# Will this change to a Trainium2 kernel pass its check?

The kernel runs 3 model parts in a row (ast, sdxl, stablelm) on the 8 cores of one Trainium2 chip. It is written with Tile and Bass and kept as a source tree under src/, which a build step joins into one file. The check builds it, runs it in the instruction-level simulator with the race detector on, and compares the outputs with a reference. The source before the change passes.

## The change

~~~diff
--- a/src/ast/attention.py
+++ b/src/ast/attention.py
@@ -3,10 +3,12 @@
 from src.common.mlp import Norm, share
 from src.common.qkv import GROUPS, Split, kqv
 from src.common.residual import project
-def qkv(k, p, i, x, pieces, filler):
+def qkv(k, p, i, x, pieces, filler, after_share=None):
     cols = p.cols
-    norm = Norm(CHUNKS, EPS, lambda c: cols.get(("g_a", i), c), lambda c: cols.get(("b_a", i), c), on_act=2, groups=GROUPS)
-    share(k, p, norm, x, pieces, filler, buffer=p.hTq)
+    g, b = (lambda c, key=key: p.early.get((key, i), c) for key in ("g_a", "b_a"))
+    share(k, p, Norm(CHUNKS, EPS, g, b, on_act=2, groups=GROUPS), x, pieces, filler, buffer=p.hTq)
+    if after_share:
+        after_share()
     k.warm(5, k.arena.banks[5])
     for tally, mark in p.h_ready:
         tally.wait(k.nc.tensor, mark)
@@ -17,7 +19,7 @@
     k.loaded(f"b_o{i}", nc.vector)
     m = k.dve.tick(nc.vector.tensor_tensor(p.xb[:, :WIDTH], p.x[:, :WIDTH], p.wide_of("b_o", i), op=ALU.add))
     tally, mark = p.got["mix"]
-    k.stream.window((60, 61)[i], (tally, mark))
+    k.stream.window((40, 38)[i], (tally, mark))
     tally.wait(nc.tensor, mark)
     return project(k, p, f"ast{i}_o", p.mix_in, CHUNKS, PIECES, k.arena.banks[0:2], m)
 
--- a/src/ast/layer.py
+++ b/src/ast/layer.py
@@ -5,27 +5,35 @@
 from src.common.consts import clear_qk, zero_row
 from src.common.dims import CORES, OWN
 from src.sdxl import memory
-def run(k, p, warm, constants, sdxl):
+def run(k, p, warm, more_loads, stages, sdxl):
     nc = k.nc
-    clear_qk(k, p.Q, p.K, p.V)
     loaded = k.loaded("x", nc.vector)
     pieces = [(0, 384, *loaded), (384, WIDTH, *loaded)]
-    k.warm(14, k.arena.banks[5])
-    p.cols.turn(k.arena.banks[0])
+    k.warm(8, k.arena.banks[5])
+    p.early.turn(k.arena.banks[0])
+    def first_steps():
+        p.cols.turn(k.arena.banks[6])
+        clear_qk(k, p.Q, p.K, p.V)
+        p.x_mark = k.dve.tick(nc.vector.tensor_copy(p.x[:, :WIDTH], p.x_in[:]))
     for i in range(LAYERS):
         x = p.x_in if i == 0 else p.x
         p.ones = zero_row(k, p.Q) if i else 0
-        qkv(k, p, i, x, pieces, warm)
         if i == 0:
-            p.x_mark = k.dve.tick(nc.vector.tensor_copy(p.x[:, :WIDTH], p.x_in[:]))
+            qkv(k, p, i, x, pieces, warm, first_steps)
+        else:
+            qkv(k, p, i, x, pieces, lambda: (memory.turn(k, sdxl), k.warm(5, k.arena.banks[5])))
         v_bias = lambda u, i=i: p.cols.by_layer("b_v", i, u // 2)
-        attend(k, p, HEADS, window=(31, 31)[i], before=constants if i == 1 else None, v_bias=v_bias)
+        attend(k, p, HEADS, window=(31, 31)[i], v_bias=v_bias)
         if i == 0:
-            p.more_loads()
+            more_loads()
         pieces = out(k, p, i)
         if i == 1:
             sdxl.load_wide(k, ("b_o",))
-        pieces = mlp(k, p, i, pieces, i == LAYERS - 1, warm, (lambda: memory.send(k, sdxl)) if i == 1 else None)
+        if i == 0:
+            pieces = mlp(k, p, i, pieces, False, warm)
+        else:
+            between = {4 * (n + 1): stage for n, stage in enumerate(stages)}
+            pieces = mlp(k, p, i, pieces, True, lambda: memory.keys_values(k, sdxl), lambda: memory.send(k, sdxl), between)
     return pieces
 def gather(k, p, y0_all):
     k.dve.wait(k.nc.gpsimd, p.x_mark)
--- a/src/ast/mlp.py
+++ b/src/ast/mlp.py
@@ -1,7 +1,7 @@
 from src.ast.config import CHUNKS, EPS, OWN_BLOCKS, PIECES
 from src.common.dims import ALU, OWN
 from src.common.mlp import Mlp, Norm, biased, hidden, share
-def mlp(k, p, i, pieces, last, filler, after_share=None):
+def mlp(k, p, i, pieces, last, filler, after_share=None, between={}):
     cols = p.cols
     norm = Norm(CHUNKS, EPS, lambda c: cols.get(("g_m", i), c), lambda c: cols.get(("b_m", i), c), on_act=2, groups=(((0,), None), ((1,), "pair")))
     c = Mlp(
@@ -19,7 +19,7 @@
     if after_share:
         after_share()
     xb_mark = biased(k, p, c)
-    hidden(k, p, c)
+    hidden(k, p, c, between)
     sibling(k, p, i)
     return own(k, p, i, xb_mark, p.y0 if last else p.x)
 def product(k, p, i, group, bank, at, cols, stop):
--- a/src/ast/plan.py
+++ b/src/ast/plan.py
@@ -5,15 +5,19 @@
 from src.common.dims import BF16, DIE, F32, HEAD, OWN, P, UNIT
 from src.common.stream import Entry, Side, rows
 from src.common.tally import Slot
-COLUMN_KEYS = ("g_a", "b_a", "g_m", "b_m", "b_up")
+EARLY_KEYS = ("g_a", "b_a")
+COLUMN_KEYS = ("g_m", "b_m", "b_up")
 WIDE_KEYS = ("b_o", "b_down")
 OWN_HEADS = HEADS.units * HEAD
+def early_columns(k):
+    parts = [(key, k.ins[f"ast_{key}"].rearrange("l n -> (l n)")) for key in EARLY_KEYS]
+    return Columns(k, "ast_early", KEPT + KEPT_PLAN["cols"][0], parts, SHARED + SHARED_PLAN["scratch"][0])
 def columns(k):
     parts = [(key, k.ins[f"ast_{key}"].rearrange("l n -> (l n)")) for key in COLUMN_KEYS]
     b_k, b_q, b_v = (k.ins[f"ast_b_{key}"] for key in "kqv")
     parts.append(("b_kq", [(0, 0, b_k[:, 0:P]), (2, 0, b_k[:, P:]), (2, HEAD, b_q[:, :HEAD]), (4, 0, b_q[:, HEAD:])]))
     parts.append(("b_v", [(0, 0, b_v[:, 0:P]), (2, 0, b_v[:, P:]), (2, HEAD, b_v[:, :HEAD])]))
-    return Columns(k, "ast", KEPT + KEPT_PLAN["cols"][0], parts, SHARED + SHARED_PLAN["scratch"][0])
+    return Columns(k, "ast", KEPT + KEPT_PLAN["cols"][0] + 96, parts, SHARED + SHARED_PLAN["scratch"][0] + 256)
 def weights(k):
     out = []
     for i in range(LAYERS):
@@ -47,7 +51,7 @@
         self.part = a.shared("ast_part", [OWN, WIDTH], BF16)
         self.sums_in = a.shared("ast_sums", [OWN, WIDTH], BF16)
         self.got = {}
-        self.cols = columns(k)
+        self.early, self.cols = early_columns(k), columns(k)
     def wide_of(self, key, layer, cols=WIDTH):
         return self.wide[:, WIDE_KEYS.index(key) * 2 + layer, :cols]
     def load_wide(self, k, i, keys=WIDE_KEYS):
--- a/src/common/consts.py
+++ b/src/common/consts.py
@@ -1,4 +1,4 @@
-from src.common.dims import ACTF, ALU, BF16, F32, P
+from src.common.dims import ACTF, ALU, BF16, F32, HEAD, P
 def identity(k):
     nc, ident = k.nc, k.ident
     m = k.pool.tick(nc.gpsimd.memset(ident[:], 1.0))
@@ -57,7 +57,7 @@
     nc = k.nc
     k.dve.tick(nc.vector.memset(Q[64:P], 0.0))
     k.dve.tick(nc.vector.memset(K[64:P], 0.0))
-    k.dve.tick(nc.vector.memset(V[:, 0], 1.0))
+    k.dve.tick(nc.vector.memset(V[:, 0, :, :, HEAD:], 1.0))
     k.dve.wait(nc.scalar, k.dve.at)
     k.act.tick(nc.scalar.activation(K[64:65], K[64:65], ACTF.Copy, scale=0.0, bias=1.0))
 def zero_row(k, Q):
--- a/src/common/mlp.py
+++ b/src/common/mlp.py
@@ -33,7 +33,7 @@
 def biased(k, p, c):
     k.loaded(c.wide[0], k.nc.vector)
     return k.dve.tick(k.nc.vector.tensor_tensor(p.xb[:, : c.width], p.x[:, : c.width], c.wide[1], op=ALU.add))
-def hidden(k, p, c):
+def hidden(k, p, c, between={}):
     nc, banks = k.nc, k.arena.banks
     unit = 0
     k.warm(5, banks[5])
@@ -49,6 +49,8 @@
         n = len(slots)
         cols = slice(slots[0] * OWN, (slots[-1] + 1) * OWN)
         for m in range(c.blocks):
+            if unit in between:
+                between[unit]()
             out = p.hid[:, m, cols]
             for i, name in enumerate(names):
                 bank = banks[(len(names) * unit + i) % 6]
--- a/src/schedule.py
+++ b/src/schedule.py
@@ -22,10 +22,11 @@
     a = ast_plan.Plan(k)
     s = sdxl_plan.Plan(k, a)
     q = lm_plan.Plan(k, s)
-    with section(k, "ast"):
+    with section(k, "ast_sdxl", apart=(y0_all,), late=lambda: hand_over(k, y0_all, "y0", ranks=(0,))):
         k.stream.add(stream_order(k, a, s, q))
+        k.stream.window(9)
+        a.early.load(nc.scalar)
         a.cols.load(nc.scalar)
-        k.stream.window(17)
         q.load_table(k)
         k.start_warm()
         identity(k)
@@ -33,23 +34,16 @@
         memory.constants(k, s)
         def warm():
             k.warm(10, k.arena.banks[5])
-        def constants():
-            memory.turn(k, s)
-            s.cols.turn(k.arena.banks[5])
-            lm_plan.constants(k, q, *k.arena.banks[4:6])
-            memory.keys_values(k, s)
         def more_loads():
             s.cols.load(nc.sync)
             q.cols.load(nc.sync)
             q.load_angles(k)
-        a.more_loads = more_loads
-        pieces = ast.run(k, a, warm, constants, s)
-    with section(k, "sdxl_attention", apart=(y0_all,), late=lambda: hand_over(k, y0_all, "y0", ranks=(0,))):
-        pieces = sdxl.attention(k, s, a.y0, pieces, a.x_mark, lambda: ast.gather(k, a, y0_all))
+        stages = [lambda: s.cols.turn(k.arena.banks[6]), *lm_plan.constants(k, q, *k.arena.banks[6:8])]
+        pieces = ast.run(k, a, warm, more_loads, stages, s)
+        sdxl.attention(k, s, a.y0, pieces, a.x_mark, lambda: ast.gather(k, a, y0_all))
     store(tc, outs[0], y0_all)
-    with section(k, "sdxl"):
-        pieces = sdxl.rest(k, s, pieces, lambda: lm.clear(k, q))
-    with section(k, "lm_norm", apart=(y1_all,), late=lambda: hand_over(k, y1_all, "y1", ranks=(0,), eng=nc.sync)):
+    with section(k, "sdxl_lm", apart=(y1_all,), late=lambda: hand_over(k, y1_all, "y1", ranks=(0,), eng=nc.sync)):
+        pieces = sdxl.rest(k, s, a.y0, lambda: lm.clear(k, q))
         lm.norm(k, q, pieces)
         sdxl.gather(k, s, y1_all)
     store(tc, outs[1], y1_all)
--- a/src/sdxl/layer.py
+++ b/src/sdxl/layer.py
@@ -12,11 +12,10 @@
     qkv(k, p, y0, pieces)
     gather()
     attend(k, p, HEADS, window=39, before=lambda: memory.spread_values(k, p), gelu=False)
+def rest(k, p, y0, after_share):
     p.load_wide(k, ("b_co", "b_down"))
     memory.clear_q2(k, p)
-    return out(k, p, y0)
-def rest(k, p, pieces, after_share):
-    return mlp(k, p, cross(k, p, pieces), after_share)
+    return mlp(k, p, cross(k, p, out(k, p, y0)), after_share)
 def gather(k, p, y1_all):
     k.dve.wait(k.nc.gpsimd, p.x_mark)
     k.exchange.send("y1", lambda me, to: [(p.y1[:, :], y1_all[me * OWN : (me + 1) * OWN, :])] if to == 0 else [])
--- a/src/sdxl/plan.py
+++ b/src/sdxl/plan.py
@@ -57,7 +57,7 @@
         return self.wide[:, WIDE_KEYS.index(key), :]
     def columns(self, k):
         parts = [(key, k.ins[f"sdxl_{key}"][:]) for key in COLUMN_KEYS]
-        return Columns(k, "sdxl", KEPT + KEPT_PLAN["cols"][0] + 480, parts, SHARED + SHARED_PLAN["scratch"][0] + 256)
+        return Columns(k, "sdxl", KEPT + KEPT_PLAN["cols"][0] + 480, parts, SHARED + SHARED_PLAN["scratch"][0] + 512)
     def memory_items(self, k):
         return [
             Side("mem", lambda: k.side("mem", self.mem[:], k.ins["sdxl_mem"][:, :]), 4096),
--- a/src/sdxl/self_attention.py
+++ b/src/sdxl/self_attention.py
@@ -29,7 +29,7 @@
     k.dve.tick(nc.vector.tensor_tensor(p.xb[:, :WRAP], y0[:, :], bias[:, :WRAP], op=ALU.add))
     m = k.dve.tick(nc.vector.tensor_tensor(p.xb[:, WRAP:], y0[:, : WIDTH - WRAP], bias[:, WRAP:], op=ALU.add))
     tally, mark = p.got["mix"]
-    k.stream.window(39, (tally, mark))
+    k.stream.window(52, (tally, mark))
     tally.wait(nc.tensor, mark)
     ex.sent("y0").wait(nc.vector, ex.sent("y0").at)
     return project(k, p, "sdxl_o", p.mix_in, CHUNKS, PIECES, k.arena.banks[0:4], m)
--- a/src/stablelm/plan.py
+++ b/src/stablelm/plan.py
@@ -44,12 +44,12 @@
         self.y = a.shared("lm_y", [P, 3, OWN_COLS], BF16)
         self.nmb, self.recs = a.kept("nmb", [P, 4, 4], BF16, tag="lm_nmb"), sdxl.maxima[2]
         self.rows = [k.nc.dram_tensor(f"y2_{t}", [n, WIDTH], BF16) for t, (_, n) in enumerate(BLOCKS)]
-        scratch = SHARED + SHARED_PLAN["scratch"][0] + 768
+        scratch = SHARED + SHARED_PLAN["scratch"][0] + 1024
         self.angles = a.put("lm_angles", [P, 2, 3, ROTARY], BF16, scratch)
         self.anglesT = a.put("lm_anglesT", [32, 2, POSITIONS], BF16, scratch + 192)
     def columns(self, k):
         parts = [(key, k.ins[f"stablelm_{key}"][:]) for key in COLUMN_KEYS]
-        return Columns(k, "lm", KEPT + KEPT_PLAN["cols"][0] + 832, parts, SHARED + SHARED_PLAN["scratch"][0] + 512)
+        return Columns(k, "lm", KEPT + KEPT_PLAN["cols"][0] + 832, parts, SHARED + SHARED_PLAN["scratch"][0] + 768)
     def load_angles(self, k):
         queue = k.nc.sync
         for i, key in enumerate(("cos", "sin")):
@@ -62,38 +62,37 @@
         k.loads["lm_table"].tick(k.nc.gpsimd.dma_start(out=self.tables[:], in_=table[:]), 16)
 def constants(k, p, bank_a, bank_b):
     nc, pool = k.nc, nc_pool(k)
-    p.cols.turn(bank_a)
-    first = p.cols.first["b_a"]
-    p.shift_mark = k.dve.tick(nc.vector.tensor_copy(p.shift[:], p.cols.cols[:, first : first + CHUNKS]))
-    k.loaded("lm_angles", nc.tensor)
-    k.loaded("lm_table", nc.tensor)
-    for i in range(2):
-        bank = bank_b
-        bank.claim(nc.tensor)
-        out = bank.ap.bitcast(BF16)
+    def columns():
+        p.cols.turn(bank_b)
+        first = p.cols.first["b_a"]
+        p.shift_mark = k.dve.tick(nc.vector.tensor_copy(p.shift[:], p.cols.cols[:, first : first + CHUNKS]))
+        k.dve.wait(nc.vector, k.dve.tick(nc.vector.memset(p.anglesT[:], 1.0)))
+        pool(lambda: nc.gpsimd.memset(p.masks[:], 0.0))
+        for i, sign in ((0, 1), (1, -1)):
+            pool(
+                lambda: nc.gpsimd.affine_select(
+                    out=p.masks[:, i], in_=p.masks[:, i], pattern=[[-sign, P]], compare_op=ALU.is_ge, fill=NEVER, base=0, channel_multiplier=sign
+                )
+            )
+    def turn(i):
+        k.loaded("lm_angles", nc.tensor)
+        bank_a.claim(nc.tensor)
+        out = bank_a.ap.bitcast(BF16)
         for c in range(3):
             n = min(P, POSITIONS - c * P)
             ins = nc.tensor.transpose(out[:ROTARY, c * P : c * P + n], p.angles[:n, i, c, :], k.ident[:n, :n])
         k.pe.wait(nc.vector, k.pe.tick(ins))
-        if i == 0:
-            m = k.dve.tick(nc.vector.memset(p.anglesT[:], 1.0))
-            k.dve.wait(nc.vector, m)
-        m = k.dve.tick(nc.vector.tensor_copy(p.anglesT[:ROTARY, i, :], out[:ROTARY, :POSITIONS]))
-        bank.give(k.dve)
-        k.dve.wait(nc.tensor, m)
-        bank = bank_a
-        bank.claim(nc.tensor)
-        ins = nc.tensor.matmul(bank.ap[:, :POSITIONS], lhsT=p.tables[:32, P:], rhs=p.anglesT[:, i, :], start=True, stop=True)
+        p.turned_mark = k.dve.tick(nc.vector.tensor_copy(p.anglesT[:ROTARY, i, :], out[:ROTARY, :POSITIONS]))
+        bank_a.give(k.dve)
+    def spread(i):
+        k.loaded("lm_table", nc.tensor)
+        k.dve.wait(nc.tensor, p.turned_mark)
+        bank_b.claim(nc.tensor)
+        ins = nc.tensor.matmul(bank_b.ap[:, :POSITIONS], lhsT=p.tables[:32, P:], rhs=p.anglesT[:, i, :], start=True, stop=True)
         k.pe.wait(nc.vector, k.pe.tick(ins))
-        k.dve.tick(nc.vector.tensor_copy((p.cos, p.sin)[i][:, :POSITIONS], bank.ap[:, :POSITIONS]))
-        bank.give(k.dve)
-    pool(lambda: nc.gpsimd.memset(p.masks[:], 0.0))
-    for i, sign in ((0, 1), (1, -1)):
-        pool(
-            lambda: nc.gpsimd.affine_select(
-                out=p.masks[:, i], in_=p.masks[:, i], pattern=[[-sign, P]], compare_op=ALU.is_ge, fill=NEVER, base=0, channel_multiplier=sign
-            )
-        )
+        k.dve.tick(nc.vector.tensor_copy((p.cos, p.sin)[i][:, :POSITIONS], bank_b.ap[:, :POSITIONS]))
+        bank_b.give(k.dve)
+    return [columns, lambda: turn(0), lambda: (spread(0), turn(1)), lambda: spread(1)]
 def nc_pool(k):
     def run(emit):
         k.pool.wait(k.nc.gpsimd, k.pool.at)
~~~

## Review

The change moves AST column loads, scratch offsets, section boundaries, stream windows and the stablelm constants. The first question is where the section, the scratch, the cols and the window names are set.

~~~text
$ grep -rnE 'scratch|"cols"|def section|def window|\.window\(|Columns\(|def hand_over|more_loads|KEPT_PLAN =|SHARED_PLAN =' src
src/sdxl/self_attention.py:32:    k.stream.window(39, (tally, mark))
src/sdxl/mlp.py:35:    k.stream.window(9, (k.pe, k.pe.at))
src/sdxl/mlp.py:71:    k.stream.window(9, *got.values())
src/sdxl/plan.py:60:        return Columns(k, "sdxl", KEPT + KEPT_PLAN["cols"][0] + 480, parts, SHARED + SHARED_PLAN["scratch"][0] + 256)
src/sdxl/cross_attention.py:111:    k.stream.window(52)
src/schedule.py:28:        k.stream.window(17)
src/schedule.py:41:        def more_loads():
src/schedule.py:45:        a.more_loads = more_loads
src/common/section.py:6:def section(k, name, apart=(), also=(), late=lambda: None):
src/common/section.py:19:def hand_over(k, tensor, name, ranks=range(CORES), eng=None):
src/common/arena.py:5:KEPT_PLAN = dict(
src/common/arena.py:34:SHARED_PLAN = dict(
src/common/arena.py:45:    scratch=(30336, 2304),
src/common/stream.py:43:    def window(self, kilobytes, *after):
src/common/mlp.py:48:            k.stream.window(c.windows[got], (tally, mark))
src/common/attend.py:6:    k.stream.window(window, p.got["v"])
src/ast/layer.py:24:            p.more_loads()
src/ast/plan.py:16:    return Columns(k, "ast", KEPT + KEPT_PLAN["cols"][0], parts, SHARED + SHARED_PLAN["scratch"][0])
src/ast/attention.py:20:    k.stream.window((60, 61)[i], (tally, mark))
src/stablelm/inputs.py:19:    k.stream.window(40, *p.got["lm_h"])
src/stablelm/plan.py:47:        scratch = SHARED + SHARED_PLAN["scratch"][0] + 768
src/stablelm/plan.py:48:        self.angles = a.put("lm_angles", [P, 2, 3, ROTARY], BF16, scratch)
src/stablelm/plan.py:49:        self.anglesT = a.put("lm_anglesT", [32, 2, POSITIONS], BF16, scratch + 192)
src/stablelm/plan.py:52:        return Columns(k, "lm", KEPT + KEPT_PLAN["cols"][0] + 832, parts, SHARED + SHARED_PLAN["scratch"][0] + 512)
~~~

The grep showed the scratch at offset 30336 with 2304 bytes in src/common/arena.py line 45, and Columns and lm_angles placed at scratch offsets. The question is what else lies near those offsets in KEPT_PLAN and SHARED_PLAN.

~~~text
$ cat -n src/common/arena.py | sed -n '1,80p'
1	from src.common.dims import BANK, BF16, F32, P
2	from src.common.tally import Slot
3	RING = 91 * 1024
4	KEPT = RING
5	KEPT_PLAN = dict(
6	    ident=(0, 256),
7	    cols=(256, 1024),
8	    wide=(1280, 9216),
9	    x=(10496, 5120),
10	    xb=(15616, 5120),
11	    xn=(20736, 2560),
12	    hT=(23296, 1920),
13	    mix_in=(25216, 1920),
14	    stats=(27136, 192),
15	    small=(27328, 64),
16	    nm2=(27392, 64),
17	    nmb=(27456, 64),
18	    recs=(27520, 64),
19	    onehot=(27584, 1024),
20	    nmc=(28608, 64),
21	    nmcT=(28672, 1152),
22	    kvc=(29824, 832),
23	    lm_tables=(30656, 512),
24	    lm_cos=(31168, 672),
25	    lm_sin=(31840, 672),
26	    lm_masks=(32512, 512),
27	    idle=(33024, 1024),
28	    lm_shift=(34048, 32),
29	    lm_bias=(34080, 32),
30	    token=(34112, 64),
31	)
32	KEPT_BYTES = 34176
33	SHARED = KEPT + KEPT_BYTES
34	SHARED_PLAN = dict(
35	    Q=(0, 3840),
36	    K=(3840, 7680),
37	    V=(11520, 3968),
38	    PT0=(15488, 4608),
39	    PT1=(20096, 4608),
40	    mixT=(24704, 2304),
41	    mixn0=(27008, 384),
42	    mixn1=(27392, 384),
43	    ast_hTq=(49920, 4608),
44	    sdxl_hTq=(57600, 7680),
45	    scratch=(30336, 2304),
46	    KTc=(33280, 2560),
47	    Vs=(27776, 2560),
48	    Vc=(35840, 3840),
49	    mem=(57600, 4096),
50	    memT=(61696, 4096),
51	    q2=(7680, 3840),
52	    PTc=(39680, 3840),
53	    mix_tok=(27904, 2560),
54	    hT_all=(49920, 7680),
55	    sdxl_part=(21760, 7680),
56	    ast_hT=(39680, 2304),
57	    ast_hid=(41984, 4608),
58	    ast_part=(46592, 1536),
59	    ast_sums=(48128, 1536),
60	    sums_in=(39680, 10240),
61	    hid=(57600, 7680),
62	    act0=(65280, 768),
63	    act1=(66048, 768),
64	    lm_hT=(0, 7680),
65	    lm_xres=(12288, 1536),
66	    lm_mix_all=(13824, 10240),
67	    lm_q=(24064, 1344),
68	    lm_k=(25408, 1344),
69	    lm_t0=(26752, 1344),
70	    lm_t1=(28096, 1344),
71	    lm_spun0=(29440, 1344),
72	    lm_spun1=(30784, 1344),
73	    lm_Q=(32128, 2688),
74	    lm_K=(34816, 2688),
75	    lm_PT0=(37504, 1920),
76	    lm_PT1=(39424, 1920),
77	    lm_V=(41344, 1600),
78	    lm_mix=(42944, 1536),
79	    lm_mixT=(44480, 1280),
80	    lm_vT=(45760, 1344),
~~~

KTc starts at 33280. Open hazards are the scratch end, the stage counts and the V memset. The question is how hidden counts unit and where the filler runs in share.

~~~text
$ cat -n src/common/mlp.py | sed -n '1,80p'
1	from src.common.dims import ACTF, ALU, OWN, P
2	from src.common.norm import layer_norm
3	class Norm:
4	    def __init__(self, chunks, eps, gain, shift, on_act, groups, lands_on=(), **layer_norm):
5	        self.chunks, self.eps, self.gain, self.shift, self.on_act = chunks, eps, gain, shift, on_act
6	        self.groups, self.lands_on, self.layer_norm = groups, lands_on, layer_norm
7	class Mlp:
8	    def __init__(self, layer, chunks, blocks, gated, bias, wide, norm, entry, windows):
9	        self.layer, self.chunks, self.blocks, self.gated = layer, chunks, blocks, gated
10	        self.bias, self.wide, self.groups, self.norm, self.entry, self.windows = bias, wide, norm.groups, norm, entry, windows
11	        self.width = chunks * P
12	def share(k, p, c, x, pieces, filler=None, buffer=None, blocks=None):
13	    nc, ex = k.nc, k.exchange
14	    sources = [(x[:, a:z], tally, mark) for a, z, tally, mark in pieces]
15	    buffer = p.hT_all if buffer is None else buffer
16	    out, sent = buffer[:, 0], ex.sent(c.groups[-1][1])
17	    for eng in (nc.vector, nc.scalar):
18	        sent.wait(eng, sent.at)
19	        if p.h_pair_read:
20	            p.h_pair_read[0].wait(eng, p.h_pair_read[1])
21	    p.h_ready = layer_norm(k, x, sources, c.eps, blocks or c.chunks, c.gain, c.shift, k.arena.banks[6:8], c.on_act, out=out, filler=filler, **c.layer_norm)
22	    for tally, mark in p.h_ready:
23	        tally.wait(nc.gpsimd, mark)
24	    if c.lands_on:
25	        ex.drain(*c.lands_on)
26	    src = out.rearrange("p c n -> p (c n)")
27	    names = {s: name for slots, name in c.groups for s in slots if s}
28	    to_slot = lambda me, to: [(src, buffer[:, me ^ to].rearrange("p c n -> p (c n)"))]
29	    ex.send(c.groups[-1][1], to_slot, distances=list(names), ends=lambda d: names[d])
30	    for slots, name in c.groups:
31	        if name:
32	            p.got[name] = ex.got(name, len([s for s in slots if s]))
33	def biased(k, p, c):
34	    k.loaded(c.wide[0], k.nc.vector)
35	    return k.dve.tick(k.nc.vector.tensor_tensor(p.xb[:, : c.width], p.x[:, : c.width], c.wide[1], op=ALU.add))
36	def hidden(k, p, c):
37	    nc, banks = k.nc, k.arena.banks
38	    unit = 0
39	    k.warm(5, banks[5])
40	    names = ("gate", "up") if c.gated else ("up",)
41	    for tally, mark in p.h_ready:
42	        tally.wait(nc.tensor, mark)
43	    for slots, got in c.groups:
44	        if got:
45	            tally, mark = p.got[got]
46	            tally.wait(nc.tensor, mark)
47	        if c.windows.get(got):
48	            k.stream.window(c.windows[got], (tally, mark))
49	        n = len(slots)
50	        cols = slice(slots[0] * OWN, (slots[-1] + 1) * OWN)
51	        for m in range(c.blocks):
52	            out = p.hid[:, m, cols]
53	            for i, name in enumerate(names):
54	                bank = banks[(len(names) * unit + i) % 6]
55	                entry, block, last = c.entry(name, m)
56	                w = k.stream.use(entry)
57	                bank.claim(nc.tensor)
58	                for j in range(c.chunks):
59	                    ins = nc.tensor.matmul(
60	                        bank.ap[:, : n * OWN].rearrange("p (r n) -> p r n", r=n),
61	                        lhsT=w[:, j, block * P : (block + 1) * P],
62	                        rhs=p.hT_all[:, slots[0] : slots[-1] + 1, j, :],
63	                        start=j == 0,
64	                        stop=j == c.chunks - 1,
65	                    )
66	                mark = k.pe.tick(ins)
67	                if last and slots is c.groups[-1][0]:
68	                    k.stream.release(entry, mark)
69	                bias, src = c.bias(name, m), bank.ap[:, : n * OWN]
70	                if i == 0:
71	                    act = p.acts[unit % 2] if c.gated else None
72	                    k.pe.wait(nc.scalar, mark)
73	                    if c.gated:
74	                        act.claim(nc.scalar)
75	                    a = k.act.tick(nc.scalar.activation(act.ap[:, : n * OWN] if c.gated else out, src, ACTF.Gelu_apprx_tanh, bias=bias))
76	                    bank.give(k.act)
77	                else:
78	                    k.pe.wait(nc.vector, mark)
79	                    k.act.wait(nc.vector, a)
80	                    k.dve.tick(nc.vector.scalar_tensor_tensor(out, src, bias, act.ap[:, : n * OWN], ALU.add, ALU.mult))
~~~

hidden runs the stage whose key is the current unit before that block, in each group. Whether each stage is reached depends on the AST block count. The question here is which banks memory.turn, keys_values and send use, which tiles they write, and what they wait for.

~~~text
$ cat -n src/sdxl/memory.py | sed -n '1,80p'
1	from src.common.dims import BF16, HEAD, P
2	from src.sdxl.config import MEM, MEM_CHUNKS, OWN_KV
3	def constants(k, p):
4	    nc = k.nc
5	    def pool(emit):
6	        k.pool.wait(nc.gpsimd, k.pool.at)
7	        k.pool.tick(emit())
8	    pool(lambda: nc.gpsimd.memset(p.Vc[:, :, HEAD], 1.0))
9	    pool(lambda: nc.gpsimd.memset(p.nmcT[:], 0.0))
10	    pool(lambda: nc.gpsimd.tensor_copy(p.onehot[:], k.ident[:, 0:4].unsqueeze(2).to_broadcast([P, 4, P])))
11	def clear_q2(k, p):
12	    nc = k.nc
13	    k.pe.wait(nc.gpsimd, k.pe.at)
14	    for side, rows in ((0, slice(HEAD, P)), (1, slice(0, HEAD))):
15	        k.pool.wait(nc.gpsimd, k.pool.at)
16	        k.pool.tick(nc.gpsimd.memset(p.q2[rows, :, side, :], 0.0))
17	def turn(k, p):
18	    nc, banks = k.nc, k.arena.banks
19	    k.loaded("mem", nc.tensor)
20	    for h in range(2):
21	        bank = banks[4 + h]
22	        bank.claim(nc.tensor)
23	        out = bank.ap.bitcast(BF16)
24	        for j in range(8):
25	            c = 8 * h + j
26	            ins = nc.tensor.transpose(out[:, j * P : (j + 1) * P], p.mem[:, c * P : (c + 1) * P], k.ident[:])
27	        k.pe.wait(nc.scalar, k.pe.tick(ins))
28	        dst = p.memT[:, 8 * h : 8 * h + 8, :]
29	        k.act.tick(nc.scalar.copy(dst, out.rearrange("p (c m) -> p c m", c=8)))
30	        bank.give(k.act)
31	    p.memT_mark = k.act.at
32	def keys_values(k, p):
33	    keys(k, p)
34	    values(k, p)
35	def keys(k, p):
36	    nc, bank = k.nc, k.arena.banks[4]
37	    w = k.stream.use("sdxl_ck")
38	    k.act.wait(nc.tensor, p.memT_mark)
39	    bank.claim(nc.tensor)
40	    for rows, col in ((P, 0), (OWN_KV - P, P)):
41	        for c in range(MEM_CHUNKS):
42	            ins = nc.tensor.matmul(
43	                bank.ap[:rows, col : col + MEM], lhsT=w[:, c, col : col + rows], rhs=p.memT[:, c, :], start=c == 0, stop=c == MEM_CHUNKS - 1
44	            )
45	    m = k.pe.tick(ins)
46	    k.stream.release("sdxl_ck", m)
47	    k.pe.wait(nc.scalar, m)
48	    k.act.tick(nc.scalar.copy(p.k_own[:, 0, :], bank.ap[:, :MEM]))
49	    k.act.tick(nc.scalar.copy(p.k_own[: OWN_KV - P, 1, :], bank.ap[: OWN_KV - P, MEM : 2 * MEM]))
50	    bank.give(k.act)
51	def values(k, p):
52	    nc, bank = k.nc, k.arena.banks[5]
53	    w = k.stream.use("sdxl_cv")
54	    bank.claim(nc.tensor)
55	    for c in range(MEM_CHUNKS):
56	        ins = nc.tensor.matmul(bank.ap[:, :OWN_KV], lhsT=p.memT[:, c, :], rhs=w[:, c, :], start=c == 0, stop=c == MEM_CHUNKS - 1)
57	    m = k.pe.tick(ins)
58	    k.stream.release("sdxl_cv", m)
59	    k.pe.wait(nc.scalar, m)
60	    k.act.tick(nc.scalar.copy(p.v_own[:], bank.ap[:, :OWN_KV]))
61	    bank.give(k.act)
62	    p.v_own_mark = k.act.at
63	def send(k, p):
64	    k.act.wait(k.nc.gpsimd, p.v_own_mark)
65	    k.exchange.send("memory", lambda me, to: key_moves(p, me) + value_moves(p, me))
66	    p.got["memory"] = k.exchange.got("memory", 8)
67	def cuts(start, count, *steps):
68	    edges = {0, count}
69	    for origin, step in steps:
70	        edges |= {e for e in range(1, count) if (start + e - origin) % step == 0}
71	    edges = sorted(edges)
72	    return [(a, b - a) for a, b in zip(edges, edges[1:])]
73	def key_moves(p, me):
74	    out, first = [], OWN_KV * me
75	    for s, n in cuts(first, OWN_KV, (0, P), (first, P)):
76	        g = first + s
77	        out.append((p.k_own[s % P : s % P + n, s // P, :], p.KTc[g % P : g % P + n, g // P, :]))
78	    return out
79	def value_moves(p, me):
80	    return [(p.v_own[:], p.Vs[:, OWN_KV * me : OWN_KV * (me + 1)])]
~~~

memory.py showed keys and values reading memT, which starts at 61696 and overlaps sdxl_hTq (arena.py 44 and 50). Peers also write sdxl_hTq, and keys_values now comes after the layer 1 mix. The question is what the SDXL share waits for before that buffer is sent.

~~~text
$ cat -n src/sdxl/self_attention.py | sed -n '1,40p'
1	from src.common.dims import ALU
2	from src.common.mlp import Norm, share
3	from src.common.qkv import GROUPS, Split, kqv
4	from src.common.residual import project
5	from src.sdxl.config import CHUNKS, EPS, HEADS, PIECES, WIDTH
6	WRAP = 768
7	def qkv(k, p, y0, pieces):
8	    cols = p.cols
9	    norm = Norm(
10	        CHUNKS,
11	        EPS,
12	        lambda c: cols.get("g_a", c),
13	        lambda c: cols.get("b_a", c),
14	        on_act=3,
15	        groups=GROUPS,
16	        targets=lambda b: [b, b + 6] if b < 4 else [b],
17	    )
18	    pieces = pieces + [(0, WIDTH - WRAP, *pieces[-1][2:])]
19	    share(k, p, norm, y0, pieces, lambda: k.warm(10, k.arena.banks[5]), buffer=p.hTq, blocks=WRAP // 128)
20	    k.warm(5, k.arena.banks[5])
21	    for tally, mark in p.h_ready:
22	        tally.wait(k.nc.tensor, mark)
23	    kqv(k, p, Split("sdxl", HEADS, CHUNKS))
24	def out(k, p, y0):
25	    nc, ex = k.nc, k.exchange
26	    bias = p.wide_of("b_o")
27	    k.loaded("sdxl_b_o", nc.vector)
28	    k.dve.wait(nc.vector, p.x_mark)
29	    k.dve.tick(nc.vector.tensor_tensor(p.xb[:, :WRAP], y0[:, :], bias[:, :WRAP], op=ALU.add))
30	    m = k.dve.tick(nc.vector.tensor_tensor(p.xb[:, WRAP:], y0[:, : WIDTH - WRAP], bias[:, WRAP:], op=ALU.add))
31	    tally, mark = p.got["mix"]
32	    k.stream.window(39, (tally, mark))
33	    tally.wait(nc.tensor, mark)
34	    ex.sent("y0").wait(nc.vector, ex.sent("y0").at)
35	    return project(k, p, "sdxl_o", p.mix_in, CHUNKS, PIECES, k.arena.banks[0:4], m)
~~~

The SDXL share names no lands_on there, and slots 2 and 3 of sdxl_hTq start at 57600 plus 2 times 1920, just below memT at 61696. The question is what the AST mlp of layer 1 exchanges, in which order against the filler, and where its block count comes from.

~~~text
$ cat -n src/ast/mlp.py | sed -n '1,60p'
1	from src.ast.config import CHUNKS, EPS, OWN_BLOCKS, PIECES
2	from src.common.dims import ALU, OWN
3	from src.common.mlp import Mlp, Norm, biased, hidden, share
4	def mlp(k, p, i, pieces, last, filler, after_share=None):
5	    cols = p.cols
6	    norm = Norm(CHUNKS, EPS, lambda c: cols.get(("g_m", i), c), lambda c: cols.get(("b_m", i), c), on_act=2, groups=(((0,), None), ((1,), "pair")))
7	    c = Mlp(
8	        f"ast{i}",
9	        CHUNKS,
10	        OWN_BLOCKS,
11	        gated=False,
12	        bias=lambda name, m: cols.get(("b_up", i), m),
13	        wide=(f"b_down{i}", p.wide_of("b_down", i)),
14	        norm=norm,
15	        entry=lambda name, m: (f"ast{i}_up{m // CHUNKS}", m % CHUNKS, m % CHUNKS == CHUNKS - 1),
16	        windows={},
17	    )
18	    share(k, p, norm, p.x, pieces, filler)
19	    if after_share:
20	        after_share()
21	    xb_mark = biased(k, p, c)
22	    hidden(k, p, c)
23	    sibling(k, p, i)
24	    return own(k, p, i, xb_mark, p.y0 if last else p.x)
25	def product(k, p, i, group, bank, at, cols, stop):
26	    for m in range(OWN_BLOCKS):
27	        w = k.stream.use(f"ast{i}_down{m // CHUNKS}")
28	        lhsT = p.hid[:, m, group * OWN : (group + 1) * OWN]
29	        ins = k.nc.tensor.matmul(bank.ap[:OWN, :cols], lhsT=lhsT, rhs=w[:, m % CHUNKS, at : at + cols], start=m == 0, stop=stop and m == OWN_BLOCKS - 1)
30	    return ins
31	def sibling(k, p, i):
32	    nc, ex = k.nc, k.exchange
33	    ex.sent("sum").wait(nc.vector, ex.sent("sum").at)
34	    for (_, _, at, cols), bank in zip(PIECES, k.arena.banks[0:2]):
35	        bank.claim(nc.tensor)
36	        k.pe.wait(nc.vector, k.pe.tick(product(k, p, i, 1, bank, at, cols, True)))
37	        k.dve.tick(nc.vector.tensor_copy(p.part[:, at : at + cols], bank.ap[:OWN, :cols]))
38	        bank.give(k.dve)
39	    k.dve.wait(nc.gpsimd, k.dve.at)
40	    ex.send("sum", lambda me, to: [(p.part[:], p.sums_in[:])], distances=(1,))
41	    p.got["sum"] = ex.got("sum", 1)
42	def own(k, p, i, xb_mark, x):
43	    nc, out = k.nc, []
44	    banks = k.arena.banks[2:4]
45	    for (_, _, at, cols), bank in zip(PIECES, banks):
46	        bank.claim(nc.tensor)
47	        ins = product(k, p, i, 0, bank, at, cols, False)
48	    m = k.pe.tick(ins)
49	    for j in range(2):
50	        k.stream.release(f"ast{i}_down{j}", m)
51	    tally, mark = p.got["sum"]
52	    tally.wait(nc.tensor, mark)
53	    for (_, _, at, cols), bank in zip(PIECES, banks):
54	        part = slice(at, at + cols)
55	        ins = nc.tensor.matmul(bank.ap[:OWN, :cols], lhsT=k.ident[:OWN, :OWN], rhs=p.sums_in[:, part], start=False, stop=True)
56	        k.pe.wait(nc.vector, k.pe.tick(ins))
57	        k.dve.wait(nc.vector, xb_mark)
58	        m = k.dve.tick(nc.vector.tensor_tensor(x[:, part], bank.ap[:OWN, :cols], p.xb[:, part], op=ALU.add))
59	        bank.give(k.dve)
60	        out.append((at, at + cols, k.dve, m))
~~~

Layer 1 exchanges pair in share and sum with distance 1 in sibling, so neither reaches the peers at distances 2 and 3; hidden gets its count from OWN_BLOCKS. The question is whether src/common/exchange.py adds a handshake before a peer writes hTq slots 2 and 3, which memT overlaps.

~~~text
$ cat -n src/common/exchange.py | sed -n '1,80p'
1	from concourse import bass
2	from src.common.chip import ARMS, ENGINES, FAR, NEAR, place_of, rank_of
3	from src.common.dims import CORES, DIE
4	from src.common.tally import Tally
5	PORTS = 32
6	class Exchange:
7	    def __init__(self, k):
8	        self.k, self.nc = k, k.nc
9	        self.arrivals, self.departures = {}, {}
10	        self.engines = {}
11	    def arrived(self, name):
12	        if name not in self.arrivals:
13	            self.arrivals[name] = Tally(self.k.tc, f"arrived_{name}")
14	        return self.arrivals[name]
15	    def sent(self, name):
16	        if name not in self.departures:
17	            self.departures[name] = Tally(self.k.tc, f"sent_{name}")
18	        return self.departures[name]
19	    def send(self, name, plan, distances=range(CORES), ends=None):
20	        ends = ends or (lambda d: name)
21	        near_only = all(d < DIE for d in distances)
22	        for d in distances:
23	            self.arrived(ends(d))
24	            self.engines[ends(d)] = 2 * ENGINES if near_only else ENGINES
25	        counts, idle = set(), []
26	        for arm in self.nc.gpsimd.switch_core_id(n=ARMS):
27	            me = rank_of(arm)
28	            transfers = []
29	            for mask, group in ((NEAR | FAR, range(0, 4)),) if near_only else ((NEAR, range(0, 4)), (FAR, range(4, 8))):
30	                pieces = []
31	                for d in distances:
32	                    if d not in group:
33	                        continue
34	                    moves = plan(me, me ^ d)
35	                    end = dict(write_sem=self.arrived(ends(d)).sem, **place_of(arm, me ^ d))
36	                    moves = [m for src, dst in moves for m in cut(src, dst)]
37	                    if mask == FAR:
38	                        moves = moves[len(moves) // 2 :] + moves[: len(moves) // 2]
39	                    pieces += [([src], [bass.Dst(dst, **end)]) for src, dst in moves]
40	                if pieces:
41	                    transfers.append(bass.RemoteDMATransfer(dma_engine_mask=mask, pieces=pieces))
42	            if transfers:
43	                self.nc.gpsimd.remote_dma_fused(transfers, local_sem=self.sent(name).sem)
44	                counts.add(ENGINES * (2 if near_only else len(transfers)))
45	            else:
46	                idle.append(rank_of(arm))
47	        assert len(counts) == 1, (name, counts)
48	        if idle:
49	            for arm in self.nc.gpsimd.switch_core_id(n=ARMS):
50	                if rank_of(arm) in idle:
51	                    self.nc.gpsimd.sem_inc(self.sent(name).sem, max(counts))
52	        self.sent(name).expect(counts.pop())
53	    def spread(self, name, src, slot, eng):
54	        self.send(name, lambda me, to: [(src, slot(me))], distances=(2, 4, 6, 1), ends=lambda d: f"{name}{d}")
55	        copy, tally = (eng.tensor_copy, self.k.dve) if eng is self.nc.vector else (eng.copy, self.k.act)
56	        for arm in eng.switch_core_id(n=ARMS):
57	            copy(slot(rank_of(arm)), src).then_inc(tally.sem, 1)
58	        marks = [(tally, tally.expect(1)), self.got(f"{name}1", 1)]
59	        for d in (2, 4, 6):
60	            tally, mark = self.got(f"{name}{d}", 1)
61	            marks.append((tally, mark))
62	            tally.wait(self.nc.gpsimd, mark)
63	            self.send(f"{name}_on", lambda me, to, d=d: [(slot(me ^ d), slot(me ^ d))], distances=(1,))
64	        return marks + [self.got(f"{name}_on", 3)]
65	    def reached(self, eng, marks, halfway):
66	        tally, mark = marks[2]
67	        tally.wait(eng, mark)
68	        halfway()
69	        for tally, mark in marks:
70	            tally.wait(eng, mark)
71	    def got(self, name, senders):
72	        return self.arrived(name), self.arrived(name).expect(self.engines[name] * senders)
73	    def drain(self, *names):
74	        for name, tally in self.departures.items():
75	            if not names or name in names:
76	                tally.wait(self.nc.gpsimd, tally.at)
77	def cut(src, dst):
78	    side = dst if "SB" in str(dst.space) else src
79	    first, n = side.start_partition(), side.shape[0]
80	    edges = [0] + [e for e in range(1, n) if (first + e) % PORTS == 0] + [n]
~~~

exchange.send showed no handshake, so a peer at distance 2 writes hTq slots without any wait on this core's memT reads in those lines. The question is where attend ran the callback before, relative to the mix sends.

~~~text
$ cat -n src/common/attend.py | sed -n '1,72p'
1	from src.common.dims import ACTF, ALU, AXIS, BF16, DIE, HEAD, P, SCALE, UNIT
2	from src.common.heads import by_chunk, mix_plan
3	def attend(k, p, heads, window, before=None, gelu=True, v_bias=None):
4	    ex, nc = k.exchange, k.nc
5	    att = Attention(k, heads, p)
6	    k.stream.window(window, p.got["v"])
7	    def after_unit(u):
8	        ex.drain("k", "v")
9	        k.act.wait(nc.gpsimd, k.act.at)
10	        ex.send("mix", mix_plan(heads, u, p.mixT, p.mix_in), distances=range(DIE))
11	        if u == heads.units - 1:
12	            n = ex.sent("past").at // 8
13	            ex.send("past", lambda me, to: [(k.ident[:32, 0:1], k.token[:, n : n + 1])], distances=(DIE,))
14	            p.got["past"] = ex.got("past", 1)
15	    ready = [(k.pool, p.ones), (k.act, k.act.at), (k.dve, k.dve.at)]
16	    ex.sent("mix").wait(nc.scalar, ex.sent("mix").at)
17	    if before:
18	        before()
19	    k.warm(2, k.arena.banks[7])
20	    att.run(ready, p.got["k"], p.got["v"], after_unit, v_bias)
21	    p.got["mix"] = ex.got("mix", DIE * heads.units)
22	    if gelu:
23	        nc.scalar.preload_act_table(ACTF.Gelu_apprx_tanh)
24	    k.warm(8, k.arena.banks[5])
25	class Attention:
26	    def __init__(self, k, heads, p):
27	        self.k, self.h = k, heads
28	        self.Q, self.K, self.V, self.mixT, self.PT, self.mixn = p.Q, p.K, p.V, p.mixT, p.PT, p.mixn
29	        b = k.arena.banks
30	        self.s_banks, self.t_banks, self.a_bank, self.r_bank = b[0:2], [b[2:4], b[4:6]], b[6], b[7]
31	        self.nm2, self.nmb, self.recs = p.maxima
32	        self.row_marks, self.t_marks, self.norm_marks, self.scored = {}, {}, {}, 0
33	    def run(self, ready, far_k, far_v, after_unit, v_bias):
34	        nc = self.k.nc
35	        self.far_k, self.far_v, self.after_unit, self.v_bias = far_k, far_v, after_unit, v_bias
36	        for tally, mark in ready:
37	            tally.wait(nc.tensor, mark)
38	        last = self.h.units - 1
39	        steps = [(0, tb, half) for half in range(2) for tb in range(3)]
40	        steps += [(u, tb, half) for u in range(1, last + 1) for tb in range(3) for half in range(2)]
41	        def scores(n, warm=0):
42	            for s in steps[:n]:
43	                self.score(*s)
44	                self.k.warm(warm, self.a_bank, P)
45	            del steps[:n]
46	        scores(6, warm=1)
47	        self.row(0)
48	        scores(2)
49	        lag = None
50	        for u in range(last + 1):
51	            for j in range(3):
52	                self.probs(u, j)
53	                scores(1 if (u, j) > (0, 0) else 2)
54	                if lag is not None:
55	                    self.values(*lag)
56	                lag = (u, j)
57	                if j == 1 and u < last:
58	                    self.row(u + 1)
59	                if j == 2 and u > 0:
60	                    self.turn(u - 1)
61	                scores(1)
62	        self.values(*lag)
63	        self.turn(last)
64	    def score(self, u, tb, half):
65	        k, nc = self.k, self.k.nc
66	        q0, bank = u * UNIT, self.s_banks[self.scored % 2]
67	        self.scored += 1
68	        if half == 1:
69	            self.far_k[0].wait(nc.tensor, self.far_k[1])
70	        bank.claim(nc.tensor)
71	        q = self.Q[:, q0 + tb * P : q0 + (tb + 1) * P]
72	        m = k.pe.tick(nc.tensor.matmul(bank.ap[:, :UNIT], lhsT=q, rhs=self.K[:, half, u, :], start=True, stop=True))
~~~

attend runs before ahead of att.run and its mix sends, so the die peers' mix wait ordered the memT reads before; now keys_values follows that mix. The question is which exchanges kqv holds in src/common/qkv.py and what GROUPS says of slots 2 and 3.

~~~text
$ cat -n src/common/qkv.py | sed -n '1,80p'
1	from src.common.dims import ACTF, ALU, DIE, HEAD, OWN, P, UNIT
2	from src.common.heads import QUARTER, by_chunk, far_plan
3	GROUPS = (((0,), None), ((1,), "pair_a"), ((2, 3), "die_a"))
4	class Split:
5	    def __init__(self, layer, heads, chunks, bias=None):
6	        self.layer, self.heads, self.chunks, self.bias, units = layer, heads, chunks, bias, heads.units
7	        self.contents = [("k", u) for u in range(units)] + [("q", u) for u in range(units)]
8	        self.k_blocks = (units + 1) // 2
9	def kqv(k, p, s):
10	    units, ex, banks, pool = s.heads.units, k.exchange, k.arena.banks, k.nc.gpsimd
11	    kq_banks, v_banks = banks[:units], banks[units : min(8, units + DIE)]
12	    for slots, got in GROUPS:
13	        if got:
14	            tally, mark = p.got[got]
15	            tally.wait(k.nc.tensor, mark)
16	        last = slots is GROUPS[-1][0]
17	        marks = [block(k, p, s, b, slots, kq_banks[b]) for b in range(s.k_blocks)]
18	        if last:
19	            for b, mark in enumerate(marks):
20	                evacuate(k, p, s, b, kq_banks[b], mark)
21	            if "past" in p.got:
22	                tally, mark = p.got["past"]
23	                tally.wait(pool, mark)
24	            send(k, p, "k", far_plan(units, K=p.K))
25	        for slot in slots:
26	            values(k, p, s, slot, v_banks[slot % len(v_banks)])
27	        if last:
28	            k.stream.release(f"{s.layer}_v")
29	            send(k, p, "v", far_plan(units, V=p.V))
30	        for b in range(s.k_blocks, units):
31	            mark = block(k, p, s, b, slots, kq_banks[b])
32	            if last:
33	                evacuate(k, p, s, b, kq_banks[b], mark)
34	    k.stream.release(f"{s.layer}_kq")
35	    p.h_pair_read = (k.pe, k.pe.at)
36	def send(k, p, name, plan):
37	    for tally in (k.dve, k.act):
38	        tally.wait(k.nc.gpsimd, tally.at)
39	    k.exchange.send(name, plan, distances=(DIE,))
40	    p.got[name] = k.exchange.got(name, 1)
41	def block(k, p, s, b, slots, bank):
42	    w = k.stream.use(f"{s.layer}_kq")
43	    a, z = slots[0], slots[-1] + 1
44	    if a == 0:
45	        bank.claim(k.nc.tensor)
46	    out = by_chunk(bank.ap[:, :UNIT], a, z - a)
47	    for c in range(s.chunks):
48	        h = p.hTq[:, a:z, c, :].rearrange("p s (c t) -> p s c t", t=QUARTER)
49	        ins = k.nc.tensor.matmul(out, lhsT=w[:, c, b * P : (b + 1) * P], rhs=h, start=c == 0, stop=c == s.chunks - 1)
50	    return k.pe.tick(ins)
51	def evacuate(k, p, s, b, bank, mark):
52	    nc = k.nc
53	    for side, (eng, tally) in enumerate(((nc.vector, k.dve), (nc.scalar, k.act))):
54	        name, u = s.contents[2 * b + side]
55	        rows = slice(side * HEAD, (side + 1) * HEAD)
56	        sent = k.exchange.sent("k")
57	        if name == "k":
58	            sent.wait(eng, sent.at)
59	        k.pe.wait(eng, mark)
60	        dst = p.K[0:HEAD, 0, u, :] if name == "k" else p.Q[0:HEAD, u * UNIT : (u + 1) * UNIT]
61	        src, bias = bank.ap[rows, :UNIT], s.bias(b)[rows] if s.bias else None
62	        if eng is nc.vector:
63	            tally.tick(nc.vector.tensor_copy(dst, src) if bias is None else nc.vector.tensor_scalar(dst, src, bias, None, ALU.add))
64	        else:
65	            tally.tick(nc.scalar.copy(dst, src) if bias is None else nc.scalar.activation(dst, src, ACTF.Identity, bias=bias))
66	        bank.give(tally)
67	def values(k, p, s, slot, bank):
68	    nc, units = k.nc, s.heads.units
69	    w = k.stream.use(f"{s.layer}_v")
70	    bank.claim(nc.tensor)
71	    cols = units * HEAD
72	    for c in range(s.chunks):
73	        ins = nc.tensor.matmul(bank.ap[:OWN, :cols], lhsT=p.hTq[:, slot, c, :], rhs=w[:, c, :], start=c == 0, stop=c == s.chunks - 1)
74	    mark = k.pe.tick(ins)
75	    to, engines = slice(QUARTER * slot, QUARTER * (slot + 1)), ((nc.vector, k.dve), (nc.scalar, k.act))
76	    for chunk in range(3):
77	        eng, tally = engines[(slot + chunk) % 2]
78	        sent = k.exchange.sent("v")
79	        sent.wait(eng, sent.at)
80	        k.pe.wait(eng, mark)
~~~

share sends slots 2 and 3 from die peers (GROUPS). The question is whether src/sdxl/layer.py puts any wait on the four die cores, or on memory, ahead of the SDXL share.

~~~text
$ cat -n src/sdxl/layer.py | sed -n '1,25p'
1	from src.common.attend import attend
2	from src.common.consts import zero_row
3	from src.common.dims import CORES, OWN
4	from src.sdxl import memory
5	from src.sdxl.config import HEADS
6	from src.sdxl.cross_attention import cross
7	from src.sdxl.mlp import mlp
8	from src.sdxl.self_attention import out, qkv
9	def attention(k, p, y0, pieces, x_mark, gather):
10	    p.x_mark = x_mark
11	    p.ones = zero_row(k, p.Q)
12	    qkv(k, p, y0, pieces)
13	    gather()
14	    attend(k, p, HEADS, window=39, before=lambda: memory.spread_values(k, p), gelu=False)
15	    p.load_wide(k, ("b_co", "b_down"))
16	    memory.clear_q2(k, p)
17	    return out(k, p, y0)
18	def rest(k, p, pieces, after_share):
19	    return mlp(k, p, cross(k, p, pieces), after_share)
20	def gather(k, p, y1_all):
21	    k.dve.wait(k.nc.gpsimd, p.x_mark)
22	    k.exchange.send("y1", lambda me, to: [(p.y1[:, :], y1_all[me * OWN : (me + 1) * OWN, :])] if to == 0 else [])
23	    k.exchange.got("y1", CORES)
~~~

src/sdxl/layer.py put no wait on all four die cores ahead of the SDXL share, so memT reads against peer writes to slots 2 and 3 are open. The question is what OWN, DIE, MEM, the chunk counts, OWN_BLOCKS and POSITIONS are, for the slot bytes, stages and scratch end.

~~~text
$ grep -rnE '^(CORES|OWN|DIE|P|UNIT|HEAD|MEM|MEM_CHUNKS|CHUNKS|WIDTH|OWN_BLOCKS|OWN_KV|POSITIONS|PADDED|ROTARY|BF16|HEADS|TOKENS|CORES, |P, |OWN, |MEM, |WIDTH, ).*=' src
src/main.py:3:DIE = ("core_b", "hbm")
src/sdxl/config.py:2:WIDTH = 1280
src/sdxl/config.py:3:CHUNKS = 10
src/sdxl/config.py:4:OWN_BLOCKS = 10
src/sdxl/config.py:5:MEM = 128
src/sdxl/config.py:6:MEM_CHUNKS = 16
src/sdxl/config.py:7:OWN_KV = 160
src/sdxl/config.py:9:HEADS = Heads(5)
src/sdxl/config.py:10:PIECES = tuple((str(i // 2), 320 * (i % 2), 320 * i, 320) for i in range(4))
src/common/dims.py:2:P = 128
src/common/dims.py:3:CORES = 8
src/common/dims.py:4:DIE = 4
src/common/dims.py:5:TOKENS = 768
src/common/dims.py:6:OWN = TOKENS // CORES
src/common/dims.py:8:HEAD = 64
src/common/dims.py:9:UNIT = 384
src/common/dims.py:11:BF16 = mybir.dt.bfloat16
src/common/exchange.py:5:PORTS = 32
src/ast/config.py:3:WIDTH = 768
src/ast/config.py:4:CHUNKS = 6
src/ast/config.py:5:OWN_BLOCKS = 12
src/ast/config.py:6:PIECES = (("", 0, 0, 384), ("", 384, 384, 384))
src/ast/config.py:8:HEADS = Heads(3)
src/ast/plan.py:10:OWN_HEADS = HEADS.units * HEAD
src/stablelm/config.py:1:WIDTH = 2048
src/stablelm/config.py:2:CHUNKS = 16
src/stablelm/config.py:4:POSITIONS = 320
src/stablelm/config.py:5:OWN = 48
src/stablelm/config.py:7:PADDED = OWN * SENDERS
src/stablelm/config.py:8:OWN_COLS = 256
src/stablelm/config.py:9:HEADS = 4
src/stablelm/config.py:10:ROTARY = 8
~~~

OWN is 768 over 8, so 96, MEM is 128 with 16 chunks, and OWN_BLOCKS 12 over two groups gives 24 units, past stage key 20. The question is whether project in src/common/residual.py makes peers wait on this core again after the mix.

~~~text
$ cat -n src/common/residual.py | sed -n '1,40p'
1	from src.common.dims import ALU, OWN
2	from src.common.proj import tokens_major
3	def project(k, p, layer, lhs, chunks, pieces, banks, xb_mark, first=0):
4	    nc, out = k.nc, []
5	    for n, ((entry, col, at, cols), bank) in enumerate(zip(pieces, banks)):
6	        w = k.stream.use(f"{layer}{entry}")
7	        bank.claim(nc.tensor)
8	        m = k.pe.tick(tokens_major(k, bank.ap[:OWN, :cols], lhs, w, chunks, col, cols))
9	        if n + 1 == len(pieces) or pieces[n + 1][0] != entry:
10	            k.stream.release(f"{layer}{entry}", m)
11	        k.pe.wait(nc.vector, m)
12	        out.append(add(k, p.x, p.xb, bank, at, cols, xb_mark))
13	    p.x_mark = k.dve.at
14	    return out
15	def add(k, x, xb, bank, at, cols, xb_mark):
16	    k.dve.wait(k.nc.vector, xb_mark)
17	    part = slice(at, at + cols)
18	    m = k.dve.tick(k.nc.vector.tensor_tensor(x[:, part], bank.ap[:OWN, :cols], xb[:, part], op=ALU.add))
19	    bank.give(k.dve)
20	    return (at, at + cols, k.dve, m)
~~~

The last lines showed that project waits on local tallies and adds no wait on peers after the mix, so nothing read orders the memT reads before the peers' SDXL writes. The run is to show whether the result is a data race.

## Verdict

1. The change moves memory.keys_values from attend of AST layer 1 to the filler of that layer's mlp, after out.
2. keys and values read memT at 61696 in SHARED (arena.py 50). sdxl_hTq starts at 57600 (line 44); a slot is 10 x 96 x 2 = 1920 bytes, so slots 2 and 3 span 61440 to 65280, which overlaps memT's 4096 bytes (61696 to 65792). share sends slots 2 and 3 from die peers (mlp.py 28-29, GROUPS).
3. Before, the reads preceded att.run on tensor, hence the mix sends (attend.py 7-20), and every die peer waits for mix in out.
4. Now they follow that mix. Layer 1 then exchanges pair and sum at distance 1 (ast/mlp.py 6, 40), memory is not waited for in sdxl qkv, exchange.send has no handshake, project waits locally. Peers at distances 2 and 3 may overwrite memT during the reads.
5. Scratch: anglesT ends at 30336 + 1024 + 192 + 1280 = 32832, below KTc at 33280: closed.
6. Stages: 2 x 12 = 24 units exceed key 20: closed.
7. Open: the tail of values, which was not read, for the smaller V memset; stream releases in the ring; the section merge.
8. Step 4 weighs most: data race likely.

Forecast: data race.

## The check

~~~text
tile_stack_ast_sdxl_stablelm.py: 38 modules, 2154 lines
E   concourse.bass_interp.WorkerRaceCondition: Worker process crashed during simulation: 3 (exit code 1), 4 (exit code 1), 7 (exit code 1), 8 (exit code 1)
E   Worker 3 raised bass_rust.RaceCondition: Multi-core race on timed_kernel/sdxl_hTq_134: prior op issued by core 2, current op issued by core 1 (detected on core 2)
E   WRITE(timed_kernel/sdxl_hTq_134) without proper synchronization with prior op READ(timed_kernel/memT_137) which is core 2 PE instruction #745, but this WRITE is only synchronized with core 2 PE instructions through #686.
E   Prior Instruction I-5906 :  PE Matmult out=[dt.float32@psum_set+2560:[[4096, 128], [1, 160]]] in=[dt.bfloat16@timed_kernel/ring_94_set+33472:[[46592, 128], [1, 160]], dt.bfloat16@timed_kernel/memT_137_set+768:[[2048, 128], [1, 128]]] start_tensor_calc=False stop_tensor_calc=False tile_size=(128, 128) tile_position=(0, 0)  layer=timed_kernel
E   Current Instruction I-7118 :  PL RemoteDMAHostgenTriggerAnt out=[dt.bfloat16@timed_kernel/sdxl_hTq_134_set+960:[[3840, 32], [1, 960]], dt.bfloat16@timed_kernel/sdxl_hTq_134_set+123840:[[3840, 32], [1, 960]], dt.bfloat16@timed_kernel/sdxl_hTq_134_set+246720:[[3840, 32], [1, 960]], dt.bfloat16@timed_kernel/sdxl_hTq_134_set+369600:[[3840, 32], [1, 960]], dt.bfloat16@timed_kernel/sdxl_hTq_134_set+1920:[[3840, 32], [1, 960]], dt.bfloat16@timed_kernel/sdxl_hTq_134_set+124800:[[3840, 32], [1, 960]], dt.bfloat16@timed_kernel/sdxl_hTq_134_set+247680:[[3840, 32], [1, 960]], dt.bfloat16@timed_kernel/sdxl_hTq_134_set+370560:[[3840, 32], [1, 960]], dt.bfloat16@timed_kernel/sdxl_hTq_134_set+2880:[[3840, 32], [1, 960]], dt.bfloat16@timed_kernel/sdxl_hTq_134_set+125760:[[3840, 32], [1, 960]], dt.bfloat16@timed_kernel/sdxl_hTq_134_set+248640:[[3840, 32], [1, 960]], dt.bfloat16@timed_kernel/sdxl_hTq_134_set+371520:[[3840, 32], [1, 960]]] in=[dt.bfloat16@timed_kernel/sdxl_hTq_134_set:[[3840, 32], [1, 960]], dt.bfloat16@timed_kernel/sdxl_hTq_134_set+122880:[[3840, 32], [1, 960]], dt.bfloat16@timed_k
E   Prior READ AP: PhysicalAccessPattern(ap=[[2048, 128], [1, 128]], offset=768, dtype=dt.bfloat16, dynamic_ap_info=None, memref='timed_kernel/memT_137', memsetref='timed_kernel/memT_137_set', shape_register=None, bass_ap=None)
E   Current WRITE AP: PhysicalAccessPattern(ap=[[3840, 32], [1, 960]], offset=371520, dtype=dt.bfloat16, dynamic_ap_info=None, memref='timed_kernel/sdxl_hTq_134', memsetref='timed_kernel/sdxl_hTq_134_set', shape_register=None, bass_ap=None)
E   Shadow view of prior READ:810
E   Shadow view of current WRITE:1170
E   Prior Instruction Traceback:
E     File "test_sim_stack_ast_sdxl_stablelm.py", line 1161, in test_tile_stack_ast_sdxl_stablelm
E       _rtest()
E     File "test_sim_stack_ast_sdxl_stablelm.py", line 867, in test_tile_stack_ast_sdxl_stablelm
E       _ret = tile_stack_ast_sdxl_stablelm_kernel(tc, ins, outs)
E     File "src/main.py:35, in tile_stack_ast_sdxl_stablelm_kernel
E       schedule__run(tc, ins, outs)
E     File "src/schedule.py:42, in schedule__run
E       pieces = ast_layer__run(k, a, warm, more_loads, stages, s)
E     File "src/ast/layer.py:36, in ast_layer__run
E       pieces = ast_mlp__mlp(k, p, i, pieces, True, lambda: sdxl_memory__keys_values(k, sdxl), lambda: sdxl_memory__send(k, sdxl), between)
E     File "src/ast/mlp.py:18, in ast_mlp__mlp
E       common_mlp__share(k, p, norm, p.x, pieces, filler)
E     File "src/common/mlp.py:21, in common_mlp__share
E       p.h_ready = common_norm__layer_norm(k, x, sources, c.eps, blocks or c.chunks, c.gain, c.shift, k.arena.banks[6:8], c.on_act, out=out, filler=filler, **c.layer_norm)
E     File "src/common/norm.py:44, in common_norm__layer_norm
E       filler()
E     File "src/ast/layer.py:36, in <lambda>
E       pieces = ast_mlp__mlp(k, p, i, pieces, True, lambda: sdxl_memory__keys_values(k, sdxl), lambda: sdxl_memory__send(k, sdxl), between)
E     File "src/sdxl/memory.py:34, in sdxl_memory__keys_values
E       sdxl_memory__values(k, p)
E     File "src/sdxl/memory.py:56, in sdxl_memory__values
E       ins = nc.tensor.matmul(bank.ap[:, :sdxl_config__OWN_KV], lhsT=p.memT[:, c, :], rhs=w[:, c, :], start=c == 0, stop=c == sdxl_config__MEM_CHUNKS - 1)
E   Current Instruction Traceback:
E     File "test_sim_stack_ast_sdxl_stablelm.py", line 1161, in test_tile_stack_ast_sdxl_stablelm
E       _rtest()
E     File "test_sim_stack_ast_sdxl_stablelm.py", line 867, in test_tile_stack_ast_sdxl_stablelm
E       _ret = tile_stack_ast_sdxl_stablelm_kernel(tc, ins, outs)
E     File "src/main.py:35, in tile_stack_ast_sdxl_stablelm_kernel
E       schedule__run(tc, ins, outs)
E     File "src/schedule.py:43, in schedule__run
...
E       self.nc.gpsimd.remote_dma_fused(transfers, local_sem=self.sent(name).sem)
E     File "concourse/bass.py", line 778, in checked
E   (The other workers' errors are in this exception's `raised`, and on stderr.)
1 failed
~~~

## Finding the cause

The run named a peer's write to sdxl_hTq against a PE read of memT in values, so bytes outside the peer-written slots of sdxl_hTq come into question for memT. The question is which lines use hT_all, memT, mem or the hTq buffers, since bytes 54528 to 57600 lie only under hT_all in the printed layout.

~~~text
$ grep -rnE 'hT_all|memT|p\.mem\b|self\.mem\b|hTq|lands_on|57600|49920|5[4-6][0-9]{3}' src
src/sdxl/self_attention.py:19:    share(k, p, norm, y0, pieces, lambda: k.warm(10, k.arena.banks[5]), buffer=p.hTq, blocks=WRAP // 128)
src/sdxl/mlp.py:15:        lands_on=("k", "v", "mix", "memory", "past"),
src/sdxl/plan.py:33:        self.hTq, self.h_pair_read = a.shared("sdxl_hTq", [P, DIE, CHUNKS, OWN], BF16), None
src/sdxl/plan.py:37:        self.mem = a.shared("mem", [MEM, MEM_CHUNKS * P], BF16)
src/sdxl/plan.py:38:        self.memT = a.shared("memT", [P, MEM_CHUNKS, MEM], BF16)
src/sdxl/plan.py:51:        self.hT_all = a.shared("hT_all", [P, 4, CHUNKS, OWN], BF16)
src/sdxl/plan.py:63:            Side("mem", lambda: k.side("mem", self.mem[:], k.ins["sdxl_mem"][:, :]), 4096),
src/sdxl/memory.py:26:            ins = nc.tensor.transpose(out[:, j * P : (j + 1) * P], p.mem[:, c * P : (c + 1) * P], k.ident[:])
src/sdxl/memory.py:28:        dst = p.memT[:, 8 * h : 8 * h + 8, :]
src/sdxl/memory.py:31:    p.memT_mark = k.act.at
src/sdxl/memory.py:38:    k.act.wait(nc.tensor, p.memT_mark)
src/sdxl/memory.py:43:                bank.ap[:rows, col : col + MEM], lhsT=w[:, c, col : col + rows], rhs=p.memT[:, c, :], start=c == 0, stop=c == MEM_CHUNKS - 1
src/sdxl/memory.py:56:        ins = nc.tensor.matmul(bank.ap[:, :OWN_KV], lhsT=p.memT[:, c, :], rhs=w[:, c, :], start=c == 0, stop=c == MEM_CHUNKS - 1)
src/common/arena.py:43:    ast_hTq=(49920, 4608),
src/common/arena.py:44:    sdxl_hTq=(57600, 7680),
src/common/arena.py:49:    mem=(57600, 4096),
src/common/arena.py:50:    memT=(61696, 4096),
src/common/arena.py:54:    hT_all=(49920, 7680),
src/common/arena.py:61:    hid=(57600, 7680),
src/common/mlp.py:4:    def __init__(self, chunks, eps, gain, shift, on_act, groups, lands_on=(), **layer_norm):
src/common/mlp.py:6:        self.groups, self.lands_on, self.layer_norm = groups, lands_on, layer_norm
src/common/mlp.py:15:    buffer = p.hT_all if buffer is None else buffer
src/common/mlp.py:24:    if c.lands_on:
src/common/mlp.py:25:        ex.drain(*c.lands_on)
src/common/mlp.py:64:                        rhs=p.hT_all[:, slots[0] : slots[-1] + 1, j, :],
src/common/qkv.py:48:        h = p.hTq[:, a:z, c, :].rearrange("p s (c t) -> p s c t", t=QUARTER)
src/common/qkv.py:73:        ins = nc.tensor.matmul(bank.ap[:OWN, :cols], lhsT=p.hTq[:, slot, c, :], rhs=w[:, c, :], start=c == 0, stop=c == s.chunks - 1)
src/ast/plan.py:38:        self.hTq = a.shared("ast_hTq", [P, DIE, CHUNKS, OWN], BF16)
src/ast/plan.py:47:        self.hT_all = a.shared("ast_hT", [P, 2, CHUNKS, OWN], BF16)
src/ast/attention.py:9:    share(k, p, Norm(CHUNKS, EPS, g, b, on_act=2, groups=GROUPS), x, pieces, filler, buffer=p.hTq)
src/stablelm/inputs.py:18:    p.got["lm_h"] = ex.spread("lm_h", src, lambda r: p.hT_all[:, r].rearrange("p c n -> p (c n)"), nc.vector)
src/stablelm/plan.py:30:        self.hT_all = a.shared("lm_hT", [P, CORES, XN_CHUNKS, OWN], BF16)
src/stablelm/heads.py:14:        lhsT, rhs = w[:, c, b * P : (b + 1) * P], p.hT_all[:, :SENDERS, c, :]
~~~

The grep showed p.hT_all as the default buffer of share (mlp.py 15) and read in hidden (mlp.py 64), while the SDXL attention share passes hTq; ast_hTq ends at 49920 plus 4608 = 54528 (arena.py 43), so memT placed at 54528 lies over the tail of hT_all and, from 57600 to 58624, over the start of mem and of sdxl_hTq (slot 0). Before patching, the open V memset remains: which columns does values write in the tail of qkv.py?

~~~text
$ cat -n src/common/qkv.py | sed -n '66,95p'
66	        bank.give(tally)
67	def values(k, p, s, slot, bank):
68	    nc, units = k.nc, s.heads.units
69	    w = k.stream.use(f"{s.layer}_v")
70	    bank.claim(nc.tensor)
71	    cols = units * HEAD
72	    for c in range(s.chunks):
73	        ins = nc.tensor.matmul(bank.ap[:OWN, :cols], lhsT=p.hTq[:, slot, c, :], rhs=w[:, c, :], start=c == 0, stop=c == s.chunks - 1)
74	    mark = k.pe.tick(ins)
75	    to, engines = slice(QUARTER * slot, QUARTER * (slot + 1)), ((nc.vector, k.dve), (nc.scalar, k.act))
76	    for chunk in range(3):
77	        eng, tally = engines[(slot + chunk) % 2]
78	        sent = k.exchange.sent("v")
79	        sent.wait(eng, sent.at)
80	        k.pe.wait(eng, mark)
81	        rows = slice(QUARTER * chunk, QUARTER * (chunk + 1))
82	        dst, src = p.V[to, 0, 0:units, chunk, 0:HEAD], bank.ap[rows, :cols].rearrange("p (u e) -> p u e", u=units)
83	        tally.tick(nc.vector.tensor_copy(dst, src) if eng is nc.vector else nc.scalar.copy(dst, src))
84	    for _, tally in engines:
85	        bank.give(tally)
~~~

values writes columns 0 to HEAD of V in half 0 for units 0:units, three chunks and four slots, and the memset now writes the columns from HEAD on, so half 0 of the units in use is covered. The patch moves memT to 54528. Does the check then pass, or does it name another pair of accesses?

The message names a peer's remote write to sdxl_hTq, issued in the SDXL share, against the PE read of memT in memory.values line 56. memT lies at 61696 to 65792, over slots 2 and 3 of sdxl_hTq (arena.py lines 44 and 50). Before the change keys_values ran in attend ahead of the layer 1 mix sends, and every die peer waits for that mix. src/ast/layer.py now passes keys_values as the filler of the layer 1 mlp, after that mix; the later pair and sum exchanges join distance 1 alone. At 54528 to 58624 memT meets mem, which memory.turn has read whole before its second copy, slot 0 of sdxl_hTq, which no peer writes, hT_all, which peers write after the SDXL mix, and hid.

~~~diff
--- a/src/common/arena.py
+++ b/src/common/arena.py
@@ -47,7 +47,7 @@
     Vs=(27776, 2560),
     Vc=(35840, 3840),
     mem=(57600, 4096),
-    memT=(61696, 4096),
+    memT=(54528, 4096),
     q2=(7680, 3840),
     PTc=(39680, 3840),
     mix_tok=(27904, 2560),
~~~

The race between memT and sdxl_hTq should be gone, since the peers' slots 1 to 3 start at 59520 and memT ends at 58624. The check likely passes; a different hazard of the section merge or the stream windows, which the first run may not have reached, remains possible.

~~~text
tile_stack_ast_sdxl_stablelm.py: 38 modules, 2154 lines
Relative error of output 0 in the simulator: 3.940e-03
Relative error of output 1 in the simulator: 4.774e-03
Relative error of output 2 in the simulator: 4.948e-03
1 passed
~~~

## Why

In src/common/arena.py, memT at 61696 overlapped slots 2 and 3 of sdxl_hTq, which die peers write in the SDXL share. Before the change, keys_values read memT in attend of AST layer 1, ahead of the mix sends that die peers wait for in out. The change made it the filler of the layer 1 mlp, after that mix, where pair and sum reach distance 1 alone. The RaceCondition set core 1's write to sdxl_hTq against core 2's PE read #745 of memT in values; the write was synchronized with core 2's PE only through #686. With memT at 54528 and the later keys_values kept, the check passed. Here, memT reads after the layer 1 mix failed while memT shared bytes with peer-written slots of sdxl_hTq; reads ahead of that mix, or memT outside those slots, held.

Read before the verdict: src/common/arena.py:1-80, src/common/mlp.py:1-80, src/sdxl/memory.py:1-80, src/sdxl/self_attention.py:1-40, src/ast/mlp.py:1-60, src/common/exchange.py:1-80, src/common/attend.py:1-72, src/common/qkv.py:1-80, src/sdxl/layer.py:1-25, src/common/residual.py:1-40.
